# Will this change to a Trainium2 kernel pass its check?

The kernel runs 3 model parts in a row (falcon3, mt5d, qwen306) on the 8 cores of one Trainium2 chip. It is written with Tile and Bass and kept as a source tree under src/, which a build step joins into one file. The check builds it, runs it in the instruction-level simulator with the race detector on, and compares the outputs with a reference. The source before the change passes.

## The change

~~~diff
--- a/src/common/consts.py
+++ b/src/common/consts.py
@@ -30,8 +30,8 @@
         self.rows = take("rows", [R + 2, 256], BF16)
         self.cols = take("cols", [128, 4, R + 2], F32)
         self.table = k.nc.inline_tensor(per_core_table(), "t_core")
-        self.first = (self.gap, self.ident_f, self.ident, self.ones_f, self.ones, self.causal, self.turn, self.pair, self.key_at, self.eps)
-        self.second = (self.ident_f, self.ident, self.ones_f, self.rows, self.cols)
+        self.all = (self.gap, self.ident_f, self.ident, self.ones_f, self.ones, self.causal, self.turn, self.pair,
+                    self.key_at, self.eps, self.rows, self.cols)
         self.at, at = {}, 0
         for name, n in ROWS:
             self.at[name] = (at, at + n)
--- a/src/common/exchange.py
+++ b/src/common/exchange.py
@@ -21,14 +21,6 @@
         self.send(dst, src, block, repeat=pattern)
     def scatter(self, dst, src, pattern, block=False):
         self.send(dst, src, block, rearrange=pattern)
-    def to_pair(self, dst, slot, src):
-        sem = self.free.pop(0)
-        for arm in self.tc.SwitchCoreId([mybir.EngineType.Pool], n=ARMS):
-            rank = arm.logical % 8
-            for target in (rank, rank ^ 1):
-                to = core_of(arm, target)
-                self.cc.remote_dma(slot(rank % 2), src, remote_sem=sem, pid=to.pnc, routing_id=to.rid, dma_engine_mask=route(arm, rank, target))
-            self.cc.wait_inc(sem, sum(route(arm, r, rank).bit_count() for r in (rank, rank ^ 1)), acquire=[dst])
     def to_first(self, dst, slot, src):
         sem = self.free.pop(0)
         for arm in self.tc.SwitchCoreId([mybir.EngineType.Pool], n=ARMS):
--- a/src/common/shards.py
+++ b/src/common/shards.py
@@ -1,9 +1,10 @@
 ALL = ("core_a", "core_b", "hbm")
+KV = ("core_a", "core_b")
 QUARTER = ("core_b", "hbm")
 HALF = ("core_a",)
 def spec():
     falcon3 = {
-        "falcon3_w_q": (None, ALL), "falcon3_w_k": (None, ALL), "falcon3_w_v": (None, ALL),
+        "falcon3_w_q": (None, ALL), "falcon3_w_k": (None, KV), "falcon3_w_v": (None, KV),
         "falcon3_w_o": (None, ALL), "falcon3_g_m": (ALL,),
         "falcon3_w_gate": (None, ALL), "falcon3_w_up": (None, ALL), "falcon3_w_down": (ALL, None),
     }
--- a/src/falcon3/attention.py
+++ b/src/falcon3/attention.py
@@ -34,7 +34,7 @@
     o = k.bank[4 + t]
     for d in range(2):
         for j in range(t + 1):
-            mm = k.pe.matmul(o[:, 128 * d:128 * d + 128], p.v[:, j, 128 * d:128 * d + 128], p.pT[t][:, j, :], start=j == 0, stop=j == t)
+            mm = k.pe.matmul(o[:, 128 * d:128 * d + 128], p.v[:, j, d::2], p.pT[t][:, j, :], start=j == 0, stop=j == t)
     k.A.wait(k.P.up(mm))
     return k.A.up(k.act.copy(p.mix[t][:], o[:, 0:256]))
 def start(k):
@@ -47,7 +47,7 @@
     k.section.finish(mixed(k, 0, p.rows[0]), p.mix[0])
     k.section.uses("P", p.p[0], p.pT[0])
     k.section.finish(p.rows[1], p.p[1])
-    k.section.uses("VA", *k.bank[0:3], k.bank[4])
+    k.section.uses("VA", *k.bank[0:3], k.bank[4], k.bank[6], k.bank[7])
 def second(k):
     p = k.f
     k.section.finish(mixed(k, 1, p.rows[1]), p.mix[1])
--- a/src/falcon3/front.py
+++ b/src/falcon3/front.py
@@ -56,70 +56,57 @@
         for t in range(2):
             last = k.dve.tensor_tensor(out[:, t::2], b[:, 256 * i + 128 * t:256 * i + 128 * t + 128], p.rbc[:, t::2], ALU.mult)
     p.turn_ready = k.V.up(last)
-def project_q(k, h):
+def project(k, name, bank, h):
     p = k.f
-    k.P.wait(p.w_in["q"][h])
+    w = getattr(p, "w" + name)
+    k.P.wait(p.w_in[name][h])
     for j in range(8 * h, 8 * h + 8):
+        k.P.wait(p.xT_in[j // 4])
         for m in range(2):
-            mm = k.pe.matmul(k.bank[4][:, 256 * m:256 * m + 256], p.wq[:, j, 128 * m:128 * m + 128], p.xT[:, j, :],
+            mm = k.pe.matmul(k.bank[bank][:, 256 * m:256 * m + 256], w[:, j, 128 * m:128 * m + 128], p.xT[:, j, :],
                              start=j == 0 and m == 0, stop=j == 15, skip_group_check=True)
     return k.P.up(mm)
-def halves(k):
+def project_v(k, h):
     p = k.f
-    for j in range(16):
-        k.P.wait(p.w_in["k"][j // 8], p.xT_in[j // 4])
-        mm = k.pe.matmul(k.bank[5][:, 0:256], p.wk[:, j, :], p.xT[:, j, :], start=j == 0, stop=j == 15)
-    k.V.wait(k.P.up(mm))
-    k.section.finish(k.V.up(k.dve.tensor_copy(p.k_half[:], k.bank[5][:, 0:256])), p.k_half, k.bank[5])
-    for j in range(16):
-        k.P.wait(p.w_in["v"][j // 8])
+    k.P.wait(p.w_in["v"][h])
+    for j in range(8 * h, 8 * h + 8):
         for t in range(2):
-            mm = k.pe.matmul(k.bank[6][:, 128 * t:128 * t + 128], p.xT[:, j, 128 * t:128 * t + 128], p.wv[:, j, :],
+            mm = k.pe.matmul(k.bank[6][:, 256 * t:256 * t + 256], p.xT[:, j, 128 * t:128 * t + 128], p.wv[:, j, :],
                              start=j == 0 and t == 0, stop=j == 15, skip_group_check=True)
-    k.A.wait(k.P.up(mm))
-    k.section.finish(k.A.up(k.act.copy(p.v_half[:], k.bank[6][:, 0:256])), p.v_half, k.bank[6])
-def send_halves(k):
+    return k.P.up(mm)
+def turn(k, bank, out, full):
     p = k.f
-    for name in "kv":
-        dst, src = getattr(p, name + "_pair"), getattr(p, name + "_half")
-        k.x.to_pair(dst[:], lambda i: dst[:, i, :], src[:])
-def turn(k, src, out, full):
-    p = k.f
+    b = k.bank[bank][:].rearrange("p (h n) -> p h n", h=2)
     k.V.wait(full, p.turn_ready)
-    k.dve.tensor_tensor(p.t1[:], src, p.cos[:].unsqueeze(1).to_broadcast([128, 2, 256]), ALU.mult)
-    both = k.V.up(k.dve.tensor_tensor(p.t2[:], src, p.sin[:].unsqueeze(1).to_broadcast([128, 2, 256]), ALU.mult))
+    k.dve.tensor_tensor(p.t1[:], b, p.cos[:].unsqueeze(1).to_broadcast([128, 2, 256]), ALU.mult)
+    both = k.V.up(k.dve.tensor_tensor(p.t2[:], b, p.sin[:].unsqueeze(1).to_broadcast([128, 2, 256]), ALU.mult))
     k.V.wait(both)
     k.dve.tensor_tensor(out[:, 0, :], p.t1[:, 0, :], p.t2[:, 1, :], ALU.subtract)
     done = k.V.up(k.dve.tensor_tensor(out[:, 1, :], p.t1[:, 1, :], p.t2[:, 0, :], ALU.add))
     k.V.wait(done)
     return done
-def first(k):
-    p, s = k.f, k.section
+def run(k, between):
+    p = k.f
     warm(k, 7, 5)
     transpose_x(k)
     token_factors(k)
-    halves(k)
-    project_q(k, 0)
-    s.uses("P", p.x_rows, p.wk, p.wv, p.wq, p.xT, k.bank[4])
-    s.uses("VA", p.x_rows, p.small, p.junk, *k.bank[0:4], k.bank[7])
-def second(k, then):
-    p, s = k.f, k.section
+    project(k, "q", 4, 0)
+    project(k, "k", 5, 0)
+    q = project(k, "q", 4, 1)
     turn_tables(k)
-    k.c.turn_cols(k, k.bank[0], None)
-    then((k.P, k.P.n))
-    q = project_q(k, 1)
-    p.k_in = turn(k, p.k_pair[:], p.k, None)
-    p.q_in = turn(k, k.bank[4][:].rearrange("p (h n) -> p h n", h=2), p.q, q)
-    s.uses("V", p.k_pair, p.k)
-    s.uses("P", p.xT, p.wq, p.diag, p.cos_rows, p.sin_rows)
-    s.uses("VA", p.small, p.rbc, p.t1, p.t2, p.cos, p.sin, p.q, k.bank[2], k.bank[3], k.bank[4], k.bank[7])
-def third(k):
-    p, s = k.f, k.section
-    v = p.v_pair[:].rearrange("p d (t n) -> p t d n", t=2)
+    k.c.turn_cols(k, k.bank[0], p.xT_in[0])
+    kk = project(k, "k", 5, 1)
+    p.q_in = turn(k, 4, p.q, q)
+    p.k_in = turn(k, 5, p.k, kk)
+    project_v(k, 0)
+    between(k)
+    k.A.wait(project_v(k, 1))
     for t in range(2):
-        last = k.act.activation(p.v[:, t, :].rearrange("p (d n) -> p d n", d=2), v[:, t], ACT.Copy, scale=p.small[:, t:t + 1])
-    p.v_in = k.A.up(last)
-    s.finish(p.v_in, p.v, p.v_pair)
-    s.uses("P", p.k, p.q)
-    s.uses("VA", p.small)
+        v = k.act.activation(p.v[:, t, :], k.bank[6][:, 256 * t:256 * t + 256], ACT.Copy, scale=p.small[:, t:t + 1])
+    p.v_in = k.A.up(v)
+    s = k.section
+    s.finish(p.k_in, k.bank[5])
+    s.finish(p.v_in, p.v)
+    s.uses("P", p.x_rows, p.xT, p.wq, p.wk, p.wv, p.diag, p.cos_rows, p.sin_rows, p.q, p.k)
+    s.uses("VA", p.x_rows, p.small, p.rbc, p.t1, p.t2, p.cos, p.sin, p.junk)
 
--- a/src/falcon3/load.py
+++ b/src/falcon3/load.py
@@ -9,11 +9,12 @@
 def qkv(k):
     p = k.f
     p.w_in = {"q": [], "k": [], "v": []}
-    for n in "kvq":
+    for names in ("qk", "v"):
         for h in range(2):
-            w = getattr(p, "w" + n)
-            src = k.ins["falcon3_w_" + n].rearrange("(p kt) n -> p kt n", kt=16)
-            p.w_in[n].append(k.w.load(w, w[:, 8 * h:8 * h + 8, :], src[:, 8 * h:8 * h + 8, :]))
+            for n in names:
+                w = getattr(p, "w" + n)
+                src = k.ins["falcon3_w_" + n].rearrange("(p kt) n -> p kt n", kt=16)
+                p.w_in[n].append(k.w.load(w, w[:, 8 * h:8 * h + 8, :], src[:, 8 * h:8 * h + 8, :]))
 def gain(k):
     p, b = k.f, k.batch[0]
     b.load(p.gain_raw, p.gain_raw[:], k.ins["falcon3_g_a"].rearrange("(p kt) -> p kt", p=128))
@@ -26,9 +27,8 @@
         b.load(dst, dst[:], k.ins[name].rearrange("(p t) d -> p t d", t=2))
 def wo(k):
     w = k.f.wo
-    src = k.ins["falcon3_w_o"].rearrange("(k p) n -> p k n", p=128)
     for h in range(2):
-        k.w.load(w, w[:, 8 * h:8 * h + 8, :], src[:, 8 * h:8 * h + 8, :])
+        k.w.load(w, *paired(k, w[:, 8 * h:8 * h + 8, :], "falcon3_w_o", 4 * h, 4 * h + 4))
 def gate_up(k, group, which="gate up"):
     p = k.f
     for n in which.split():
--- a/src/falcon3/plan.py
+++ b/src/falcon3/plan.py
@@ -8,7 +8,7 @@
         A = a.region("A")
         self.x_rows = A.take("f_x_rows", [128, 2, 2048], BF16, EARLY)
         self.xT = A.take("f_xT", [128, 16, 256], BF16, EARLY)
-        self.wq, self.wk, self.wv = (A.take(f"f_w{n}", [128, 16, 256 if n == "q" else 128], BF16, EARLY) for n in "qkv")
+        self.wq, self.wk, self.wv = (A.take(f"f_w{n}", [128, 16, 256], BF16, EARLY) for n in "qkv")
         self.wo = A.take("f_wo", [128, 16, 256], BF16, (F_FRONT, F_WO2))
         B = a.region("B0"), a.region("B1")
         self.gate, self.up = ([r.take(f"f_{n}{g}", [128, 4, 1024], BF16, (F_FRONT, F_FFN)) for g in range(4)] for r, n in zip(B, ("gate", "up")))
@@ -18,11 +18,6 @@
         self.x1_all = [E.take(f"f_x1_all{t}", [128, 8, 256], BF16, (F_WO, F_FFN2)) for t in range(2)]
         self.x1_own = E.take("f_x1_own", [128, 8, 64], BF16, (F_WO2, M_SELF))
         self.ssq_all = E.take("f_ssq_all", [8, 256], F32, (F_WO, F_FFN))
-        P = a.region("E", 16, 2)
-        self.k_pair = P.take("f_k_pair", [128, 2, 256], BF16, EARLY)
-        self.v_pair = P.take("f_v_pair", [128, 2, 256], BF16, EARLY)
-        P = a.region("S", 17, 1)
-        self.k_half, self.v_half = (P.take(f"f_{n}_half", [128, 256], BF16, EARLY) for n in "kv")
         E = a.region("E", 0)
         self.part_in = [E.take(f"f_part_in{i}", [128, 8, n], BF16, (F_DOWN, M_SELF)) for i, n in enumerate((192, 320))]
         E = a.region("E", 8)
--- a/src/qwen306/ffn.py
+++ b/src/qwen306/ffn.py
@@ -1,3 +1,4 @@
+from src.common.arena import BF16
 from src.common.kernel import ACT, ALU
 from src.common.products import added, columns, plain
 def parts(k, w, src, depth, bank, out, after, loaded):
@@ -36,13 +37,14 @@
     p, c = k.q, k.c
     k.P.wait(total_in)
     for h in range(2):
-        b = k.bank[banks[h]]
+        b = k.bank[banks[h]].bitcast(BF16)
         for i in range(4):
-            full = k.pe.transpose(b[0:16, 256 * (i // 2) + i % 2:256 * (i // 2) + i % 2 + 255:2], p.y2T[:, 4 * h + i, :], c.ident_f[:])
+            full = k.pe.transpose(b[0:16, 128 * i:128 * i + 128], p.y2T[:, 4 * h + i, :], c.ident[:])
         line, copy = (k.A, k.act.copy) if h else (k.V, k.dve.tensor_copy)
         line.wait(k.P.up(full))
-        line.up(copy(p.y2r[:, 512 * h:512 * h + 512], b[0:16, :]))
-    k.section.uses("P", p.y2T, c.ident_f)
+        dst = p.y2r[:, 512 * h:512 * h + 512].rearrange("p (c n m) -> p c m n", c=2, m=2)
+        line.up(copy(dst, b[0:16, 0:512].rearrange("p (c m n) -> p c m n", c=2, m=2)))
+    k.section.uses("P", p.y2T, c.ident)
     k.section.uses("VA", p.y2r, *(k.bank[i] for i in banks))
 def store(k):
     k.sp.dma_start(out=k.outs[2][:, :], in_=k.q.y2r[:])
--- a/src/qwen306/plan.py
+++ b/src/qwen306/plan.py
@@ -44,6 +44,6 @@
         self.act = E.take("q_act", [128, 48], F32, live)
         self.hid = E.take("q_hid", [128, 3, 16], BF16, live)
         S = a.region("S", 8, 5)
-        self.y2T = S.take("q_y2T", [128, 8, 16], F32, (Q_FFN, Q_OUT))
+        self.y2T = S.take("q_y2T", [128, 8, 16], BF16, (Q_FFN, Q_OUT))
         self.y2r = S.take("q_y2r", [16, 1024], BF16, (Q_FFN, Q_OUT))
 
--- a/src/schedule.py
+++ b/src/schedule.py
@@ -22,21 +22,14 @@
         k.c.load(k)
         k.c.load_core(k)
         load.qkv(k)
+        load.wo(k)
+        load.gate_up(k, 0)
         k.c.make_rest(k)
-        front.first(k)
-        k.section.uses("PVAG", *k.c.first)
-    front.send_halves(k)
-    with Section(k):
-        front.second(k, lambda mark: (k.w.hold(mark), load.wo(k), load.gate_up(k, 0)))
-        k.section.uses("PVA", *k.c.second)
-    with Section(k):
-        front.third(k)
-        attention.start(k)
+        front.run(k, attention.start)
         front.own_x(k)
         warm(k, 7, 2)
         attention.first(k)
-        k.section.uses("P", p.x_rows, k.c.ident)
-        k.section.uses("V", k.c.causal)
+        k.section.uses("PVAG", *k.c.all)
     attention.send(k, 0)
     with Section(k):
         attention.second(k)
@@ -165,7 +158,7 @@
         warm(k, 7, 3)
         hid = q_ffn.hidden(k, 6, 0, lambda: tables(k, SILU))
         q_ffn.parts(k, p.down, p.hid, 3, 2, p.part[1], hid, p.w_in["down"])
-        warm(k, 7, 12)
+        warm(k, 7, 8)
     k.x.to_first(p.sum2[:], lambda r: p.sum2[:, r, :], p.part[1][:])
     with Section(k):
         y2 = q_ffn.total(k, p.sum2, 3, p.y2T)
@@ -180,8 +173,8 @@
     m.norm = Columns(k, 6, 32, 768, m.sq, m.hg, m.r)
     q.norm = Columns(k, 8, 16, 1024, q.sq, q.hg, q.r)
     k.turner = cache.Turner(k)
-    into = (f.k_pair, f.v_pair, *f.mix_all, *f.x1_all, f.ssq_all, f.x1_own, *f.part_in, m.k_all, *m.v_all, m.ck_all, m.cv_all, m.h_all, m.part_in, m.next_in, q.sum1, q.sum2)
-    k.x = Exchange(k, 24, [t[:] for t in into] + [t[:, :] for t in (k.y0_all, k.y1_all, k.tail_all)])
+    into = (*f.mix_all, *f.x1_all, f.ssq_all, f.x1_own, *f.part_in, m.k_all, *m.v_all, m.ck_all, m.cv_all, m.h_all, m.part_in, m.next_in, q.sum1, q.sum2)
+    k.x = Exchange(k, 22, [t[:] for t in into] + [t[:, :] for t in (k.y0_all, k.y1_all, k.tail_all)])
     with tc.manual_schedule():
         falcon3(k)
         mt5d(k)
~~~

## Review

The diff replaces the exchanged key and value halves by full projections in front.py and merges three sections into one. Starting from that hunk: which waits, banks and engines do transpose_x, token_factors and turn_tables use before the new run, and what does the old halves wait for?

~~~text
$ cat -n src/falcon3/front.py | sed -n '1,80p'
1	from src.common import norms
2	from src.common.arena import BF16
3	from src.common.kernel import ACT, ALU, ds
4	from src.common.warm import warm
5	from src.falcon3.config import DIM
6	def transpose_x(k):
7	    p, c = k.f, k.c
8	    p.xT_in, free = [], {}
9	    for i in range(8):
10	        t, q = i // 4, i % 4
11	        b = k.bank[q].bitcast(BF16)
12	        k.P.wait(p.x_in[t], c.ident_in, free.get(q))
13	        for m in range(4):
14	            full = k.pe.transpose(b[:, 128 * m:128 * m + 128], p.x_rows[:, t, 4 * q + m::16], c.ident[:])
15	        full = k.P.up(full)
16	        out = p.xT[:, 4 * q:4 * q + 4, 128 * t:128 * t + 128]
17	        if i % 2 == 0:
18	            k.V.wait(full, p.gain_in)
19	            gain = p.gain[:, 4 * q:4 * q + 4].unsqueeze(2).to_broadcast([128, 4, 128])
20	            free[q] = k.V.up(k.dve.tensor_tensor(out, b[:, 0:512].rearrange("p (m n) -> p m n", m=4), gain, ALU.mult))
21	        else:
22	            k.A.wait(full, p.gain_in)
23	            for m in range(4):
24	                last = k.act.activation(out[:, m, :], b[:, 128 * m:128 * m + 128], ACT.Copy, scale=p.gain[:, 4 * q + m:4 * q + m + 1])
25	            free[q] = k.A.up(last)
26	        if t:
27	            p.xT_in.append(free[q])
28	def own_x(k):
29	    p = k.f
30	    b = k.bank[3].bitcast(BF16)
31	    for m in range(2):
32	        for t in range(2):
33	            full = k.pe.transpose(b[:, 256 * m + 128 * t:256 * m + 128 * t + 128], p.x_rows[:, t, ds(k.rank * 256 + m, 128, 2)], k.c.ident[:])
34	    k.A.wait(k.P.up(full))
35	    p.own_done = k.A.up(k.act.copy(p.x_ownT[:], b[:, 0:512].rearrange("p (m n) -> p m n", m=2)))
36	    k.section.finish(p.own_done, p.x_ownT, k.bank[3])
37	def token_factors(k):
38	    p, ssq = k.f, None
39	    k.A.wait(k.c.ones_in)
40	    for t in range(2):
41	        k.A.wait(p.x_in[t], ssq)
42	        ssq = k.A.up(k.act.activation(p.junk[:], p.x_rows[:, t, :], ACT.Square, accum_out=p.small[:, t:t + 1]))
43	    p.factors_in = norms.rsqrt(k, p.small[:, 0:2], p.small[:, 0:2], DIM, ssq)
44	def turn_tables(k):
45	    p, c = k.f, k.c
46	    k.P.wait(c.ones_in, p.xT_in[2])
47	    for t, bank in enumerate((7, 2)):
48	        rows = norms.across(k, p.rbc[:, 128 * t:128 * t + 128], p.small[:, t:t + 1], p.diag, k.bank[bank], t, p.factors_in)
49	    b = k.bank[3].bitcast(BF16)
50	    k.P.wait(c.rows_in, p.xT_in[3])
51	    for i, src in enumerate((p.cos_rows, p.sin_rows)):
52	        for t in range(2):
53	            full = k.pe.transpose(b[:, 256 * i + 128 * t:256 * i + 128 * t + 128], src[:, t, :], c.ident[:])
54	    k.V.wait(k.P.up(full), rows)
55	    for i, out in enumerate((p.cos, p.sin)):
56	        for t in range(2):
57	            last = k.dve.tensor_tensor(out[:, t::2], b[:, 256 * i + 128 * t:256 * i + 128 * t + 128], p.rbc[:, t::2], ALU.mult)
58	    p.turn_ready = k.V.up(last)
59	def project_q(k, h):
60	    p = k.f
61	    k.P.wait(p.w_in["q"][h])
62	    for j in range(8 * h, 8 * h + 8):
63	        for m in range(2):
64	            mm = k.pe.matmul(k.bank[4][:, 256 * m:256 * m + 256], p.wq[:, j, 128 * m:128 * m + 128], p.xT[:, j, :],
65	                             start=j == 0 and m == 0, stop=j == 15, skip_group_check=True)
66	    return k.P.up(mm)
67	def halves(k):
68	    p = k.f
69	    for j in range(16):
70	        k.P.wait(p.w_in["k"][j // 8], p.xT_in[j // 4])
71	        mm = k.pe.matmul(k.bank[5][:, 0:256], p.wk[:, j, :], p.xT[:, j, :], start=j == 0, stop=j == 15)
72	    k.V.wait(k.P.up(mm))
73	    k.section.finish(k.V.up(k.dve.tensor_copy(p.k_half[:], k.bank[5][:, 0:256])), p.k_half, k.bank[5])
74	    for j in range(16):
75	        k.P.wait(p.w_in["v"][j // 8])
76	        for t in range(2):
77	            mm = k.pe.matmul(k.bank[6][:, 128 * t:128 * t + 128], p.xT[:, j, 128 * t:128 * t + 128], p.wv[:, j, :],
78	                             start=j == 0 and t == 0, stop=j == 15, skip_group_check=True)
79	    k.A.wait(k.P.up(mm))
80	    k.section.finish(k.A.up(k.act.copy(p.v_half[:], k.bank[6][:, 0:256])), p.v_half, k.bank[6])
~~~

The printed lines show transpose_x cycling banks 0 to 3 with free[q], turn_tables taking banks 7, 2 and 3, and the old halves using banks 5 and 6. The diff passes attention.start into run and changes the value stride in mixed. From the attention.py hunk: which banks, tiles and waits do scores, mixed, start and first use?

~~~text
$ cat -n src/falcon3/attention.py | sed -n '1,78p'
1	from src.common.arena import BF16
2	from src.common.kernel import ACT, ALU, X
3	from src.falcon3.config import SCALE
4	def scores(k, t):
5	    p, c = k.f, k.c
6	    n = 128 * (t + 1)
7	    b = k.bank[t]
8	    k.P.wait(p.q_in, p.k_in)
9	    for d in range(2):
10	        mm = k.pe.matmul(b[:, 0:n], p.q[:, d, 128 * t:128 * t + 128], p.k[:, d, 0:n], start=d == 0, stop=d == 1)
11	    m = p.small[:, 4 + 4 * t:5 + 4 * t]
12	    k.V.wait(k.P.up(mm))
13	    k.V.wait(k.V.up(k.dve.tensor_tensor(p.s[t][:, 0:n], b[:, 0:n], c.causal[:, 256 - n:256], ALU.add)))
14	    k.V.wait(k.V.up(k.dve.reduce_max(m, p.s[t][:, 0:n], X)))
15	    k.A.wait(k.V.up(k.dve.tensor_scalar(m, m, -SCALE, None, ALU.mult)))
16	    r = p.small[:, 5 + 4 * t:6 + 4 * t]
17	    return k.A.up(k.act.activation(p.p[t][:, 0:n], p.s[t][:, 0:n], ACT.Exp, bias=m, scale=SCALE, accum_out=r))
18	def weigh(k, t, exps):
19	    p = k.f
20	    n = 128 * (t + 1)
21	    r = p.small[:, 5 + 4 * t:6 + 4 * t]
22	    k.V.wait(exps)
23	    k.V.wait(k.V.up(k.dve.reciprocal(r, r)))
24	    return k.V.up(k.dve.tensor_scalar(p.p[t][:, 0:n], p.p[t][:, 0:n], r, None, ALU.mult))
25	def mixed(k, t, rows):
26	    p, c = k.f, k.c
27	    b = k.bank[2 + t].bitcast(BF16)
28	    k.P.wait(rows)
29	    for j in range(t + 1):
30	        full = k.pe.transpose(b[:, 128 * j:128 * j + 128], p.p[t][:, 128 * j:128 * j + 128], c.ident[:])
31	    k.V.wait(k.P.up(full))
32	    turned = k.V.up(k.dve.tensor_copy(p.pT[t][:, 0:t + 1, :], b[:, 0:128 * (t + 1)].rearrange("p (j n) -> p j n", n=128)))
33	    k.P.wait(turned, p.v_in)
34	    o = k.bank[4 + t]
35	    for d in range(2):
36	        for j in range(t + 1):
37	            mm = k.pe.matmul(o[:, 128 * d:128 * d + 128], p.v[:, j, 128 * d:128 * d + 128], p.pT[t][:, j, :], start=j == 0, stop=j == t)
38	    k.A.wait(k.P.up(mm))
39	    return k.A.up(k.act.copy(p.mix[t][:], o[:, 0:256]))
40	def start(k):
41	    p = k.f
42	    p.exps = [scores(k, t) for t in range(2)]
43	    k.section.uses("A", *p.s)
44	def first(k):
45	    p = k.f
46	    p.rows = [weigh(k, t, p.exps[t]) for t in range(2)]
47	    k.section.finish(mixed(k, 0, p.rows[0]), p.mix[0])
48	    k.section.uses("P", p.p[0], p.pT[0])
49	    k.section.finish(p.rows[1], p.p[1])
50	    k.section.uses("VA", *k.bank[0:3], k.bank[4])
51	def second(k):
52	    p = k.f
53	    k.section.finish(mixed(k, 1, p.rows[1]), p.mix[1])
54	    k.section.uses("P", p.p[1], p.pT[1], p.v, k.c.ident)
55	    k.section.uses("VA", k.bank[3], k.bank[5])
56	def send(k, t):
57	    k.x.gather(k.f.mix_all[t][:], k.f.mix[t][:], "R p f -> S p R f")
~~~

Scores write banks 0 and 1 after q_in and k_in, and mixed writes banks 2+t and 4+t, so bank 0 rests on who last reads it in turn_cols. The diff calls c.turn_cols with xT_in[0] where None stood, and merges the constant tuples. In consts.py: which engine reads bank 0, what is waited, and who sets ident_in, ones_in and rows_in?

~~~text
$ cat -n src/common/consts.py | sed -n '14,93p'
14	        t[c, :, 1] = float(c == 0)
15	    return t
16	class Consts:
17	    def __init__(self, k):
18	        region = k.arena.region("K")
19	        take = lambda name, shape, dtype: region.take("c_" + name, shape, dtype, LIFE)
20	        self.gap = take("gap", [128, 128], F32)
21	        self.ident_f, self.ident = take("ident_f", [128, 128], F32), take("ident", [128, 128], BF16)
22	        self.ones_f, self.ones = take("ones_f", [128, 128], F32), take("ones", [128, 128], BF16)
23	        self.causal = take("causal", [128, 256], F32)
24	        self.turn = take("turn", [128, 128], F32)
25	        self.pair = take("pair", [128, 16], F32)
26	        self.zero = take("zero", [128, 512], BF16)
27	        self.core = take("core", [128, 2], F32)
28	        self.key_at = take("key_at", [128, 192], F32)
29	        self.eps = take("eps", [128, 1], F32)
30	        self.rows = take("rows", [R + 2, 256], BF16)
31	        self.cols = take("cols", [128, 4, R + 2], F32)
32	        self.table = k.nc.inline_tensor(per_core_table(), "t_core")
33	        self.first = (self.gap, self.ident_f, self.ident, self.ones_f, self.ones, self.causal, self.turn, self.pair, self.key_at, self.eps)
34	        self.second = (self.ident_f, self.ident, self.ones_f, self.rows, self.cols)
35	        self.at, at = {}, 0
36	        for name, n in ROWS:
37	            self.at[name] = (at, at + n)
38	            at += n
39	    def col(self, name):
40	        lo, hi = self.at[name]
41	        return self.cols[:, 0:2, lo:hi].rearrange("p m r -> p r m")
42	    def head(self, i, j):
43	        return self.cols[:, 2 + j, R + i:R + i + 1]
44	    def load(self, k):
45	        b, ins = k.batch[1], k.ins
46	        for name, n in ROWS:
47	            lo, hi = self.at[name]
48	            b.load(self.rows, self.rows[lo:hi, :], ins[name].rearrange("(r n) -> r n", r=n))
49	        for j, (gain, part) in enumerate((("qwen306_g_qn", "qwen306_cos"), ("qwen306_g_kn", "qwen306_sin"))):
50	            b.load(self.rows, self.rows[R:R + 1, 128 * j:128 * j + 128], ins[gain].rearrange("(r n) -> r n", r=1))
51	            for h in (0, 64):
52	                b.load(self.rows, self.rows[R + 1:R + 2, 128 * j + h:128 * j + h + 64], ins[part][:, :])
53	        self.rows_in = b.close()
54	    def load_core(self, k):
55	        b = k.batch[2]
56	        b.load(self.core, self.core[:], self.table[ds(k.pool.partition_id(), 1), :, :].rearrange("c p n -> (c p) n"))
57	        self.core_in = b.close()
58	    def make(self, k):
59	        line, g, v = k.G, k.pool, k.dve
60	        gap = line.up(g.iota(self.gap[:], [[1, 128]], base=0, channel_multiplier=-1, allow_small_or_imprecise_dtypes=True))
61	        k.V.wait(gap)
62	        v.tensor_scalar(self.ident[:], self.gap[:], 0.0, None, ALU.is_equal)
63	        self.ident_in = k.V.up(v.tensor_scalar(self.ident_f[:], self.gap[:], 0.0, None, ALU.is_equal))
64	        self.zero_in = line.up(g.memset(self.zero[:], 0.0))
65	        g.memset(self.ones_f[:], 1.0)
66	        g.memset(self.ones[:], 1.0)
67	        self.ones_in = line.up(g.memset(self.eps[:], EPS))
68	        g.memset(self.causal[:, 0:128], 0.0)
69	        self.iotas = line.up(g.iota(self.key_at[:], [[1, 192]], base=0, channel_multiplier=0, allow_small_or_imprecise_dtypes=True))
70	        for q in range(4):
71	            rows = self.pair[32 * q:32 * q + 32, :]
72	            k.G.wait(self.iotas)
73	            self.iotas = line.up(g.iota(rows, [[-2, 16]], base=8 * q, channel_multiplier=1, allow_small_or_imprecise_dtypes=True))
74	    def turn_cols(self, k, bank, free):
75	        k.P.wait(self.rows_in, self.ident_in, free)
76	        b, n = bank.bitcast(BF16), R + 2
77	        views = (self.rows[:, 0::2], self.rows[:, 1::2], self.rows[:, 0:128], self.rows[:, 128:256])
78	        for i, view in enumerate(views):
79	            full = k.pe.transpose(b[:, n * i:n * i + n], view, self.ident[0:n, 0:n])
80	        k.V.wait(k.P.up(full))
81	        self.cols_in = k.V.up(k.dve.tensor_copy(self.cols[:], b[:, 0:4 * n].rearrange("p (i n) -> p i n", i=4)))
82	        k.section.uses("V", bank)
83	    def make_rest(self, k):
84	        v = k.dve
85	        k.V.wait(self.iotas)
86	        v.tensor_scalar(self.causal[:, 128:256], self.gap[:], 0.0, NEG, ALU.is_gt, ALU.mult)
87	        minus = k.V.up(v.tensor_scalar(self.turn[:], self.gap[:], -64.0, -1.0, ALU.is_equal, ALU.mult))
88	        k.V.wait(minus)
89	        v.scalar_tensor_tensor(self.turn[:], self.gap[:], 64.0, self.turn[:], ALU.is_equal, ALU.add)
90	        square = k.V.up(v.tensor_scalar(self.pair[:], self.pair[:], -0.5, None, ALU.add))
91	        k.V.wait(square)
92	        square = k.V.up(v.tensor_tensor(self.pair[:], self.pair[:], self.pair[:], ALU.mult))
93	        k.V.wait(square)
~~~

Bank 0 is read at line 81 on the vector line, so q_in, raised later on that line, covers scores' write to bank 0; that hazard closes. The diff drops k.w.hold and merges sections with uses and finish. Where are Section, uses, finish, hold, load, wait, up, paired, warm and the arena's take and region defined?

~~~text
$ grep -rnE 'class |def (uses|finish|hold|load|wait|up|paired|warm|region|take|close|across|rsqrt|route|make|enter|__exit__|__enter__)\b|\.hold\(|paired\(' src
src/schedule.py:30:        front.second(k, lambda mark: (k.w.hold(mark), load.wo(k), load.gate_up(k, 0)))
src/schedule.py:56:        k.w.hold(warm(k, 4, 23))
src/schedule.py:80:        k.w.hold(k.f.tile_in[9])
src/qwen306/plan.py:3:class Plan:
src/qwen306/cache.py:2:class Turner:
src/qwen306/load.py:1:def paired(k, name, source):
src/qwen306/load.py:18:        paired(k, n, "w_" + n[1:])
src/qwen306/load.py:23:    paired(k, "gate", "w_gate")
src/qwen306/load.py:24:    paired(k, "up", "w_up")
src/common/warm.py:1:def warm(k, bank, count):
src/common/arena.py:11:class Arena:
src/common/arena.py:26:    def region(self, name, at=0.0, size=None):
src/common/arena.py:32:class Region:
src/common/arena.py:35:    def take(self, name, shape, dtype, live):
src/common/lines.py:1:class Counter:
src/common/lines.py:5:    def up(self, ins, by=1):
src/common/lines.py:9:class Line(Counter):
src/common/lines.py:13:    def wait(self, *marks):
src/common/lines.py:21:class Section:
src/common/lines.py:24:    def __enter__(self):
src/common/lines.py:31:    def finish(self, mark, *tensors):
src/common/lines.py:34:    def uses(self, engines, *tensors):
src/common/lines.py:37:    def __exit__(self, *exc):
src/common/stream.py:3:class Stream:
src/common/stream.py:8:    def load(self, tensor, dst, src):
src/common/stream.py:17:    def hold(self, *marks):
src/common/stream.py:27:class Batch:
src/common/stream.py:30:    def load(self, tensor, dst, src):
src/common/stream.py:33:    def close(self):
src/common/consts.py:16:class Consts:
src/common/consts.py:44:    def load(self, k):
src/common/consts.py:58:    def make(self, k):
src/common/exchange.py:8:def route(arm, source, target):
src/common/exchange.py:10:class Exchange:
src/common/exchange.py:40:    def close(self):
src/common/norms.py:3:def rsqrt(k, out, total, dim, after):
src/common/norms.py:7:def across(k, out, col, diag, bank, t, after):
src/common/norms.py:15:class Columns:
src/common/kernel.py:10:class Kernel:
src/mt5d/plan.py:3:class Plan:
(55 lines in all)
~~~

The grep placed Section, finish, uses and wait in src/common/lines.py at lines 13 to 34, hold and load in src/common/stream.py, and stopped before src/falcon3, so paired for falcon3 is still unread. Starting with lines.py, since the merged sections lean on it: what does section exit wait for, and how are marks of finish and uses kept?

~~~text
$ cat -n src/common/lines.py | sed -n '1,60p'
1	class Counter:
2	    def __init__(self, k, name):
3	        self.sem, self.n, self.base = k.tc.alloc_semaphore(name), 0, 0
4	        k.counters.append(self)
5	    def up(self, ins, by=1):
6	        ins.then_inc(self.sem, by)
7	        self.n += by
8	        return self, self.n
9	class Line(Counter):
10	    def __init__(self, k, eng, name):
11	        super().__init__(k, name)
12	        self.eng, self.seen, self.name = eng, {}, name
13	    def wait(self, *marks):
14	        for m in marks:
15	            if m is None:
16	                continue
17	            who, n = m
18	            if n > who.base and n > self.seen.get(who, 0):
19	                self.eng.wait_ge(who.sem, n - who.base)
20	                self.seen[who] = n
21	class Section:
22	    def __init__(self, k):
23	        self.k, self.done, self.rest = k, {}, {}
24	    def __enter__(self):
25	        for c in self.k.counters:
26	            c.base = c.n
27	        self.body = self.k.tc.tile_critical(done=self.done)
28	        self.body.__enter__()
29	        self.k.section = self
30	        return self
31	    def finish(self, mark, *tensors):
32	        who, n = mark
33	        self.done.setdefault((who.sem, n - who.base), []).extend(t[:] for t in tensors)
34	    def uses(self, engines, *tensors):
35	        for t in tensors:
36	            self.rest.setdefault(id(t), (t, set()))[1].update(engines)
37	    def __exit__(self, *exc):
38	        if exc[0] is None:
39	            for c in self.k.counters:
40	                if c.n > c.base:
41	                    self.finish((c, c.n))
42	            for t, engines in self.rest.values():
43	                lines = [getattr(self.k, e) for e in engines]
44	                lines = [c for c in lines if c.n > c.base]
45	                assert lines, f"no engine of {engines} has a mark here: {t.name}"
46	                for c in lines:
47	                    self.finish((c, c.n), t)
48	        self.k.section = None
49	        return self.body.__exit__(*exc)
~~~

The lines showed that exit adds the last mark of each counter that has a mark in the section, and of each engine named by uses that has one, so the merged tuples under P, V, A and G are held to the last marks. The diff removes k.w.hold from before load.wo. In stream.py: what do load and hold count and wait for, and can more loads in one section collide on a semaphore?

~~~text
$ cat -n src/common/stream.py | sed -n '1,45p'
1	from src.common.lines import Counter
2	DEPTH = 6
3	class Stream:
4	    def __init__(self, k):
5	        self.k, self.line = k, k.S
6	        self.slots = [Counter(k, f"w{i}") for i in range(DEPTH)]
7	        self.depth, self.marks = 4, []
8	    def load(self, tensor, dst, src):
9	        slot = self.slots[len(self.marks) % DEPTH]
10	        self.line.wait((slot, slot.n))
11	        if len(self.marks) >= self.depth:
12	            self.line.wait(self.marks[-self.depth])
13	        mark = slot.up(self.line.eng.dma_start(out=dst, in_=src), 16)
14	        self.marks.append(mark)
15	        self.k.section.finish(mark, tensor)
16	        return mark
17	    def hold(self, *marks):
18	        self.line.wait(*marks)
19	    def hold_sent(self, tensor):
20	        sp = self.line.eng
21	        sp.clobber_nop([sp.lower_ap(tensor[:])])
22	        self.k.section.uses("P", tensor)
23	    def hold_for(self, *tensors):
24	        sp = self.line.eng
25	        sp.keepalive_nop([sp.lower_ap(t[:]) for t in tensors])
26	        self.k.section.uses("P", *tensors)
27	class Batch:
28	    def __init__(self, k, name, engine):
29	        self.k, self.count, self.tensors, self.engine = k, Counter(k, name), {}, engine
30	    def load(self, tensor, dst, src):
31	        self.count.up(self.engine.dma_start(out=dst, in_=src), 16)
32	        self.tensors[id(tensor)] = tensor
33	    def close(self):
34	        mark = (self.count, self.count.n)
35	        self.k.section.finish(mark, *self.tensors.values())
36	        return mark
~~~

The diff calls paired in src/falcon3/load.py for the output weights and strides the value by d::2 in mixed. In load.py: what row does paired put in each chunk of wo, what does gain, cos and sin loading look like, and what does the diff's 4*h argument select?

~~~text
$ cat -n src/falcon3/load.py | sed -n '1,60p'
1	def x(k):
2	    p = k.f
3	    src = k.ins["falcon3_x"].rearrange("(t p) d -> p t d", p=128)
4	    p.x_in = [k.w.load(p.x_rows, p.x_rows[:, t, :], src[:, t, :]) for t in range(2)]
5	def paired(k, tensor, name, lo, hi):
6	    src = k.ins[name].rearrange("(c p m) n -> p c (m n)", p=128, m=2)
7	    dst = tensor.rearrange("p (c m) n -> p c (m n)", m=2)
8	    return dst, src[:, lo:hi]
9	def qkv(k):
10	    p = k.f
11	    p.w_in = {"q": [], "k": [], "v": []}
12	    for n in "kvq":
13	        for h in range(2):
14	            w = getattr(p, "w" + n)
15	            src = k.ins["falcon3_w_" + n].rearrange("(p kt) n -> p kt n", kt=16)
16	            p.w_in[n].append(k.w.load(w, w[:, 8 * h:8 * h + 8, :], src[:, 8 * h:8 * h + 8, :]))
17	def gain(k):
18	    p, b = k.f, k.batch[0]
19	    b.load(p.gain_raw, p.gain_raw[:], k.ins["falcon3_g_a"].rearrange("(p kt) -> p kt", p=128))
20	    k.V.wait(b.close())
21	    p.gain_in = k.V.up(k.dve.tensor_copy(p.gain[:], p.gain_raw[:]))
22	    k.section.uses("VA", p.gain, p.gain_raw)
23	def turn_rows(k):
24	    p, b = k.f, k.batch[1]
25	    for dst, name in ((p.cos_rows, "falcon3_cos"), (p.sin_rows, "falcon3_sin")):
26	        b.load(dst, dst[:], k.ins[name].rearrange("(p t) d -> p t d", t=2))
27	def wo(k):
28	    w = k.f.wo
29	    src = k.ins["falcon3_w_o"].rearrange("(k p) n -> p k n", p=128)
30	    for h in range(2):
31	        k.w.load(w, w[:, 8 * h:8 * h + 8, :], src[:, 8 * h:8 * h + 8, :])
32	def gate_up(k, group, which="gate up"):
33	    p = k.f
34	    for n in which.split():
35	        w = getattr(p, n)[group]
36	        p.ffn_in.setdefault(group, []).append(k.w.load(w, *paired(k, w[:], "falcon3_w_" + n, 2 * group, 2 * group + 2)))
37	def down(k):
38	    src = k.ins["falcon3_w_down"].rearrange("(k p) n -> p k n", p=128)
39	    k.f.down_in = [k.w.load(k.f.down, k.f.down[:, j, :], src[:, j, :]) for j in range(8)]
~~~

The stream waits for its slot's last count before reuse, so counts stay distinct, and paired puts row 256c+2p+m in chunk 2c+m, which matches the columns d::2 of mixed. The diff doubles f_wk and f_wv in region A. In plan.py: which tiles lie in A, S and E with which live ranges, and what does EARLY span?

~~~text
$ cat -n src/falcon3/plan.py | sed -n '1,62p'
1	from src.common.arena import BF16, F32
2	from src.common.stages import F_ATT, F_DOWN, F_DOWN2, F_FFN, F_FFN2, F_FRONT, F_WO, F_WO2, M_QKV, M_SELF
3	EARLY = (F_FRONT, F_FRONT)
4	class Plan:
5	    def __init__(self, a):
6	        self.tile_in = {}
7	        self.ffn_in = {}
8	        A = a.region("A")
9	        self.x_rows = A.take("f_x_rows", [128, 2, 2048], BF16, EARLY)
10	        self.xT = A.take("f_xT", [128, 16, 256], BF16, EARLY)
11	        self.wq, self.wk, self.wv = (A.take(f"f_w{n}", [128, 16, 256 if n == "q" else 128], BF16, EARLY) for n in "qkv")
12	        self.wo = A.take("f_wo", [128, 16, 256], BF16, (F_FRONT, F_WO2))
13	        B = a.region("B0"), a.region("B1")
14	        self.gate, self.up = ([r.take(f"f_{n}{g}", [128, 4, 1024], BF16, (F_FRONT, F_FFN)) for g in range(4)] for r, n in zip(B, ("gate", "up")))
15	        self.down = a.region("C").take("f_down", [128, 8, 2048], BF16, (F_FRONT, M_QKV))
16	        E = a.region("E")
17	        self.mix_all = [E.take(f"f_mix_all{t}", [128, 8, 256], BF16, (F_ATT, F_WO2)) for t in range(2)]
18	        self.x1_all = [E.take(f"f_x1_all{t}", [128, 8, 256], BF16, (F_WO, F_FFN2)) for t in range(2)]
19	        self.x1_own = E.take("f_x1_own", [128, 8, 64], BF16, (F_WO2, M_SELF))
20	        self.ssq_all = E.take("f_ssq_all", [8, 256], F32, (F_WO, F_FFN))
21	        P = a.region("E", 16, 2)
22	        self.k_pair = P.take("f_k_pair", [128, 2, 256], BF16, EARLY)
23	        self.v_pair = P.take("f_v_pair", [128, 2, 256], BF16, EARLY)
24	        P = a.region("S", 17, 1)
25	        self.k_half, self.v_half = (P.take(f"f_{n}_half", [128, 256], BF16, EARLY) for n in "kv")
26	        E = a.region("E", 0)
27	        self.part_in = [E.take(f"f_part_in{i}", [128, 8, n], BF16, (F_DOWN, M_SELF)) for i, n in enumerate((192, 320))]
28	        E = a.region("E", 8)
29	        self.part = [E.take(f"f_part{i}", [128, 8, n], BF16, (F_DOWN, M_SELF)) for i, n in enumerate((192, 320))]
30	        self.junk = a.region("E", 8).take("f_junk", [128, 2048], BF16, EARLY)
31	        S = a.region("S", 0, 8)
32	        self.q, self.k, self.v = (S.take(f"f_{n}", [128, 2, 256], BF16, (F_FRONT, F_ATT)) for n in "qkv")
33	        self.mix = [S.take(f"f_mix{t}", [128, 256], BF16, (F_ATT, F_WO2)) for t in range(2)]
34	        self.x_ownT = S.take("f_x_ownT", [128, 2, 256], BF16, (F_FRONT, F_WO2))
35	        self.rbc = S.take("f_rbc", [128, 256], F32, (F_FRONT, F_FFN2))
36	        self.small = S.take("f_small", [128, 16], F32, (F_FRONT, F_FFN))
37	        F = a.region("S", 8, 9)
38	        self.t1, self.t2 = (F.take(f"f_t{i}", [128, 2, 256], F32, EARLY) for i in (1, 2))
39	        self.cos, self.sin = (F.take(f"f_{n}", [128, 256], F32, EARLY) for n in ("cos", "sin"))
40	        self.cos_rows, self.sin_rows = (F.take(f"f_{n}_rows", [128, 2, 128], BF16, EARLY) for n in ("cos", "sin"))
41	        self.diag = F.take("f_diag", [128, 2, 128], F32, EARLY)
42	        self.gain, self.gain_raw = F.take("f_gain", [128, 16], F32, EARLY), F.take("f_gain_raw", [128, 16], BF16, EARLY)
43	        W = a.region("S", 8, 8)
44	        self.x1f = [W.take(f"f_x1f{t}", [128, 2, 128], F32, (F_WO, F_FFN)) for t in range(2)]
45	        self.x1g = [W.take(f"f_x1g{t}", [128, 256], BF16, (F_WO, F_FFN)) for t in range(2)]
46	        self.sq = [W.take(f"f_sq{t}", [128, 256], BF16, (F_WO, F_WO2)) for t in range(2)]
47	        self.x1b = W.take("f_x1b", [128, 8, 64], BF16, (F_WO, F_FFN))
48	        self.ssq = W.take("f_ssq", [1, 256], F32, (F_WO, F_FFN))
49	        self.diag2 = W.take("f_diag2", [128, 2, 128], F32, (F_WO, F_FFN))
50	        T = a.region("S", 17, 4)
51	        self.s = [T.take(f"f_s{t}", [128, 256], F32, (F_ATT, F_ATT)) for t in range(2)]
52	        self.p = [T.take(f"f_p{t}", [128, 256], BF16, (F_ATT, F_ATT)) for t in range(2)]
53	        self.pT = [T.take(f"f_pT{t}", [128, 2, 128], BF16, (F_ATT, F_ATT)) for t in range(2)]
54	        self.hid = a.region("S", 0).take("f_hid", [128, 8, 256], BF16, (F_FFN, M_QKV))
55	        self.act = [a.region("S", 4 + 3 * t).take(f"f_act{t}", [128, 256], F32, (F_FFN, F_FFN2)) for t in range(2)]
56	        self.glu = [a.region("S", 16 + 2 * t).take(f"f_glu{t}", [128, 2, 256], F32, (F_FFN, F_FFN2)) for t in range(2)]
57	        Y = a.region("S", 8, 5)
58	        self.y0T = Y.take("f_y0T", [128, 16, 32], BF16, (F_DOWN, M_SELF))
59	        self.y0r = Y.take("f_y0r", [32, 2048], BF16, (F_DOWN, M_SELF))
~~~

The grep placed Arena, region and take in src/common/arena.py from line 11, and the diff frees the E and S slices while doubling two tiles in region A. In arena.py: how large is region A, how does take place tiles by live range, and what does it do when a region is full?

~~~text
$ cat -n src/common/arena.py | sed -n '1,60p'
1	from concourse import mybir
2	KIB = 1024
3	REGIONS = {"K": 7, "A": 48, "B0": 32, "B1": 32, "C": 32, "D": 15, "E": 18, "S": 21, "X": 2.5}
4	F32, BF16 = mybir.dt.float32, mybir.dt.bfloat16
5	SIZE = {F32: 4, BF16: 2}
6	def row_bytes(shape, dtype):
7	    size = SIZE[dtype]
8	    for n in shape[1:]:
9	        size *= n
10	    return size
11	class Arena:
12	    def __init__(self, nc):
13	        self.nc, self.total = nc, int(sum(REGIONS.values()) * KIB)
14	        self.base = -(-nc._sbuf_addr_for_side(None) // 32) * 32
15	        self.slab = nc.alloc_sbuf_tensor("slab", [128, self.total], mybir.dt.uint8)
16	        self.taken = []
17	        self.bank = [nc.alloc_psum_tensor(f"bank{i}", [128, 512], F32) for i in range(8)]
18	    def place(self, name, shape, dtype, at, live):
19	        end = at + row_bytes(shape, dtype)
20	        assert at % 32 == 0 and end <= self.total, (name, at, end)
21	        for other, lo, hi, span in self.taken:
22	            apart = at >= hi or end <= lo or live[0] > span[1] or span[0] > live[1]
23	            assert apart, f"{name} {at}..{end} {live} meets {other} {lo}..{hi} {span}"
24	        self.taken.append((name, at, end, live))
25	        return self.nc.alloc_sbuf_tensor_at(name, list(shape), dtype, offset=self.base + at)
26	    def region(self, name, at=0.0, size=None):
27	        names = list(REGIONS)
28	        start = int(sum(REGIONS[n] for n in names[:names.index(name)]) * KIB)
29	        end = start + int(REGIONS[name] * KIB)
30	        at = start + int(at * KIB)
31	        return Region(self, at, end if size is None else at + int(size * KIB))
32	class Region:
33	    def __init__(self, arena, at, end):
34	        self.arena, self.at, self.end = arena, at, end
35	    def take(self, name, shape, dtype, live):
36	        t = self.arena.place(name, shape, dtype, self.at, live)
37	        self.at += -(-row_bytes(shape, dtype) // 32) * 32
38	        assert self.at <= self.end, f"{name}: region over by {self.at - self.end}"
39	        return t
~~~

The schedule.py hunk moves load.wo and load.gate_up ahead of make_rest and shortens a warm. In schedule.py: what stands before front.run in the section, and what declares its tiles?

~~~text
$ cat -n src/schedule.py | sed -n '1,75p'
1	from src.common.consts import Consts
2	from src.common.exchange import Exchange
3	from src.common.kernel import Kernel
4	from src.common.lines import Section
5	from src.common.norms import Columns
6	from src.common.warm import warm
7	from src.falcon3 import attention, down, ffn, front, load, plan, reduce, wo
8	from src.mt5d import attention as m_attention, cross, ffn as m_ffn, load as m_load, memory, out, plan as m_plan, qkv, reduce as m_reduce
9	from src.qwen306 import attention as q_attention, cache, ffn as q_ffn, load as q_load, plan as q_plan, qkv as q_qkv
10	LN_EXP, SILU, GELU = "natural_log_exp_and_others", "silu_and_others", "gelu_apprx_tanh_and_others"
11	def tables(k, name):
12	    k.act.preload_act_table_set(name)
13	def falcon3(k):
14	    p = k.f
15	    with Section(k):
16	        tables(k, LN_EXP)
17	        k.rank = k.pe.partition_id()
18	        load.x(k)
19	        k.c.make(k)
20	        load.gain(k)
21	        load.turn_rows(k)
22	        k.c.load(k)
23	        k.c.load_core(k)
24	        load.qkv(k)
25	        k.c.make_rest(k)
26	        front.first(k)
27	        k.section.uses("PVAG", *k.c.first)
28	    front.send_halves(k)
29	    with Section(k):
30	        front.second(k, lambda mark: (k.w.hold(mark), load.wo(k), load.gate_up(k, 0)))
31	        k.section.uses("PVA", *k.c.second)
32	    with Section(k):
33	        front.third(k)
34	        attention.start(k)
35	        front.own_x(k)
36	        warm(k, 7, 2)
37	        attention.first(k)
38	        k.section.uses("P", p.x_rows, k.c.ident)
39	        k.section.uses("V", k.c.causal)
40	    attention.send(k, 0)
41	    with Section(k):
42	        attention.second(k)
43	    attention.send(k, 1)
44	    with Section(k):
45	        warm(k, 4, 14)
46	    for t in range(2):
47	        with Section(k):
48	            if t == 0:
49	                k.w.hold_sent(p.mix[1])
50	                load.gate_up(k, 1, "gate")
51	            wo.run(k, t)
52	        wo.send(k, t)
53	    with Section(k):
54	        wo.squares(k)
55	        wo.residual(k)
56	        k.w.hold(warm(k, 4, 23))
57	        load.gate_up(k, 1, "up")
58	    wo.send_squares(k)
59	    wo.send_residual(k)
60	    with Section(k):
61	        ffn.start(k, 0)
62	    with Section(k):
63	        ffn.start(k, 1)
64	        k.w.depth = 6
65	        for group in (2, 3):
66	            load.gate_up(k, group)
67	        load.down(k)
68	        m_load.first(k, "kvq")
69	        m_load.memory(k)
70	        m_load.second(k)
71	        ffn.finish(k, lambda: tables(k, SILU))
72	        down.first(k)
73	        down.product(k, (4, 5))
74	    down.send(k, 0)
75	def mt5d(k):
~~~

Region A now holds six tiles of 8 KiB in 48 KiB, wo moves to 40..48 KiB, and lines 21 to 23 of arena.py refuse tiles that meet while live. The diff also removes the pair tiles and narrows q_y2T. Who else lies in region A, who writes y2T, what still names removed tiles, and how are exchange semaphores allotted and across ordered?

~~~text
$ grep -rnE 'region\("A"|region\([a-z]|y2T|_pair\b|[kv]_half|\.free\b|diag\[|def total|c\.(first|second)\b' src
src/schedule.py:27:        k.section.uses("PVAG", *k.c.first)
src/schedule.py:31:        k.section.uses("PVA", *k.c.second)
src/schedule.py:171:        y2 = q_ffn.total(k, p.sum2, 3, p.y2T)
src/schedule.py:183:    into = (f.k_pair, f.v_pair, *f.mix_all, *f.x1_all, f.ssq_all, f.x1_own, *f.part_in, m.k_all, *m.v_all, m.ck_all, m.cv_all, m.h_all, m.part_in, m.next_in, q.sum1, q.sum2)
src/qwen306/plan.py:15:        A = a.region("A")
src/qwen306/plan.py:47:        self.y2T = S.take("q_y2T", [128, 8, 16], F32, (Q_FFN, Q_OUT))
src/qwen306/ffn.py:12:def total(k, parts_in, bank, out):
src/qwen306/ffn.py:41:            full = k.pe.transpose(b[0:16, 256 * (i // 2) + i % 2:256 * (i // 2) + i % 2 + 255:2], p.y2T[:, 4 * h + i, :], c.ident_f[:])
src/qwen306/ffn.py:45:    k.section.uses("P", p.y2T, c.ident_f)
src/common/arena.py:26:    def region(self, name, at=0.0, size=None):
src/common/exchange.py:15:        self.free = list(self.cc.sems)
src/common/exchange.py:17:        sem = self.free.pop(0)
src/common/exchange.py:24:    def to_pair(self, dst, slot, src):
src/common/exchange.py:25:        sem = self.free.pop(0)
src/common/exchange.py:33:        sem = self.free.pop(0)
src/common/norms.py:10:    d = k.V.up(k.dve.tensor_scalar(diag[:, t, :], c.ident_f[:], col, None, ALU.mult))
src/common/norms.py:12:    mm = k.P.up(k.pe.matmul(bank[:, 0:128], c.ones_f[:], diag[:, t, :], start=True, stop=True))
src/mt5d/plan.py:19:        A = a.region("A")
src/falcon3/front.py:73:    k.section.finish(k.V.up(k.dve.tensor_copy(p.k_half[:], k.bank[5][:, 0:256])), p.k_half, k.bank[5])
src/falcon3/front.py:80:    k.section.finish(k.A.up(k.act.copy(p.v_half[:], k.bank[6][:, 0:256])), p.v_half, k.bank[6])
src/falcon3/front.py:84:        dst, src = getattr(p, name + "_pair"), getattr(p, name + "_half")
src/falcon3/front.py:85:        k.x.to_pair(dst[:], lambda i: dst[:, i, :], src[:])
src/falcon3/front.py:111:    p.k_in = turn(k, p.k_pair[:], p.k, None)
src/falcon3/front.py:113:    s.uses("V", p.k_pair, p.k)
src/falcon3/front.py:118:    v = p.v_pair[:].rearrange("p d (t n) -> p t d n", t=2)
src/falcon3/front.py:122:    s.finish(p.v_in, p.v, p.v_pair)
src/falcon3/plan.py:8:        A = a.region("A")
src/falcon3/plan.py:22:        self.k_pair = P.take("f_k_pair", [128, 2, 256], BF16, EARLY)
src/falcon3/plan.py:23:        self.v_pair = P.take("f_v_pair", [128, 2, 256], BF16, EARLY)
src/falcon3/plan.py:25:        self.k_half, self.v_half = (P.take(f"f_{n}_half", [128, 256], BF16, EARLY) for n in "kv")
~~~

The grep showed removed names only in hunks that the diff rewrites, semaphores popped one per send, and across fed by a vector write; it did not show total's body or who lies at A 40..48 KiB. What does total write into its out argument, which tiles do the two other A regions take, with which live ranges, and in what stage order?

~~~text
$ grep -rnE 'added\(|parts_in|tensor_[a-z]+\(out\b|A\.take|F_FRONT.*F_ATT.*F_WO|A = a\.region|live =|^ +(hidden|stage)' src
src/qwen306/plan.py:15:        A = a.region("A")
src/qwen306/plan.py:17:        self.wq = A.take("q_wq", [128, 8, 256], BF16, late)
src/qwen306/plan.py:18:        self.wk = A.take("q_wk", [128, 8, 128], BF16, late)
src/qwen306/plan.py:19:        self.wv = A.take("q_wv", [128, 8, 128], BF16, late)
src/qwen306/plan.py:20:        self.wo = A.take("q_wo", [128, 2, 1024], BF16, late)
src/qwen306/plan.py:21:        self.down = A.take("q_down", [128, 3, 1024], BF16, late)
src/qwen306/plan.py:23:        live = (M_CO, Q_OUT)
src/qwen306/ffn.py:12:def total(k, parts_in, bank, out):
src/qwen306/ffn.py:15:    k.V.wait(added(k, b, lambda s: parts_in[:, s, :], 128), p.x_in)
src/qwen306/ffn.py:16:    k.section.uses("P", parts_in, k.c.ident)
src/qwen306/ffn.py:18:    return k.V.up(k.dve.tensor_tensor(out[:], b[:, 0:128].rearrange("p (i n) -> p i n", i=8), p.x[:], ALU.add))
src/qwen306/qkv.py:7:    k.V.wait(added(k, b, lambda s: k.m.next_in[:, s, :], 96))
src/common/stages.py:1:F_FRONT, F_ATT, F_WO, F_WO2, F_FFN, F_FFN2, F_DOWN, F_DOWN2 = range(8)
src/common/tokens.py:10:            k.dve.tensor_copy(out[:, :, at:at + n], src)
src/common/products.py:10:def added(k, bank, parts, width, last=None):
src/common/norms.py:26:        self.ready = k.V.up(k.dve.tensor_tensor(out[:].rearrange(split, m=2), x.rearrange(split, m=2), wide, ALU.mult))
src/common/norms.py:57:        return k.V.up(k.dve.tensor_tensor(out, self.gained[:, :, 0:m], wide, ALU.mult))
src/mt5d/reduce.py:7:    k.V.wait(added(k, b, lambda s: p.part_in[:, s, :], 144))
src/mt5d/plan.py:19:        A = a.region("A")
src/mt5d/plan.py:21:            setattr(self, n, A.take("m_" + n, [128, 6, 768], BF16, (F_FFN, last)))
src/mt5d/plan.py:33:        live = (F_DOWN2, Q_ATT)
src/mt5d/qkv.py:18:    return k.V.up(k.dve.tensor_tensor(out, b, k.m.r[:, 0:n].unsqueeze(1).to_broadcast([128, 6, n]), ALU.mult))
src/falcon3/reduce.py:9:    line.wait(added(k, b, lambda s: p.part_in[i][:, s, :], n, x1))
src/falcon3/front.py:20:            free[q] = k.V.up(k.dve.tensor_tensor(out, b[:, 0:512].rearrange("p (m n) -> p m n", m=4), gain, ALU.mult))
src/falcon3/front.py:57:            last = k.dve.tensor_tensor(out[:, t::2], b[:, 256 * i + 128 * t:256 * i + 128 * t + 128], p.rbc[:, t::2], ALU.mult)
src/falcon3/front.py:92:    k.dve.tensor_tensor(out[:, 0, :], p.t1[:, 0, :], p.t2[:, 1, :], ALU.subtract)
src/falcon3/front.py:93:    done = k.V.up(k.dve.tensor_tensor(out[:, 1, :], p.t1[:, 1, :], p.t2[:, 0, :], ALU.add))
src/falcon3/plan.py:8:        A = a.region("A")
src/falcon3/plan.py:9:        self.x_rows = A.take("f_x_rows", [128, 2, 2048], BF16, EARLY)
src/falcon3/plan.py:10:        self.xT = A.take("f_xT", [128, 16, 256], BF16, EARLY)
src/falcon3/plan.py:11:        self.wq, self.wk, self.wv = (A.take(f"f_w{n}", [128, 16, 256 if n == "q" else 128], BF16, EARLY) for n in "qkv")
src/falcon3/plan.py:12:        self.wo = A.take("f_wo", [128, 16, 256], BF16, (F_FRONT, F_WO2))
~~~

The grep showed total writing out once by one add, the m_ tiles of line 21 living from F_FFN, after F_WO2, and the stage order; it did not show the value of late for the q_ tiles. Ordering and banks close on the lines read, while rsqrt's engine, the Exchange body and late stay open. Does the changed kernel pass the check?

## Verdict

1. The change replaces exchanged key and value halves by full projections, merges three sections, and strides values.
2. Banks: scores write banks 0 and 1 after q_in and k_in; turn_cols reads bank 0 on V (consts.py:81) before them. Bank 1's A reader is covered by the new xT_in waits. The tables in bank 3 and q in bank 4 are read on V before q_in (front.py:54-58, the diff's turn), and V waits at front.py:54 for the mark that across returned for bank 2 (front.py:48); bank 5 leaves by finish at k_in.
3. Lost section ends: transpose_x puts both t of a chunk on one engine, so xT_in covers both. V waits turn_ready; t1 and t2 reuse waits done. The value scale reads small after factors_in through V and P (norms.py:10-12).
4. Layout: d::2 yields row 256c+2p+m in chunk 2c+m, as paired loads it (load.py:5-8). The w_k order over (core_a, core_b) likely matches rank // 2.
5. Memory: six 8 KiB tiles fill A's 48 KiB; wo ends at F_WO2, the m_ tiles start at F_FFN. The q_ span late was not read.
6. Stream slots wait for their own count (stream.py:10), so dropping hold opens no count.
7. y2T is written by one add (ffn.py:18), so bf16 likely rounds once; the transposed order matches.
8. Open, weighed small: rsqrt's engine, late, Exchange's opening handshake. The heaviest risk, bank reuse in the merged section, closes.

Forecast: passes.

## The check

~~~text
tile_stack_falcon3_mt5d_qwen306.py: 41 modules, 1756 lines
Relative error of output 0 in the simulator: 4.502e-03
Relative error of output 1 in the simulator: 7.207e-03
Relative error of output 2 in the simulator: 7.343e-03
1 passed
~~~

## What the pass rests on

The changed kernel passed, with output errors from 4.502e-03 to 7.343e-03, so the forecast held. In the diff, project waits on xT_in before each chunk, where halves did so before at front.py:70; transpose_x writes the second token half on V or A. Does the check name f_xT when that one wait is taken out?

The wait on p.xT_in in project holds PE's reads of f_xT until V or A has written both token halves of a chunk. PE's earlier free[q] waits in transpose_x (front.py:12) cover the first halves, written at i below 4. The second halves, at i from 4 to 7, have no other wait ahead of project for q, half 0, since turn_tables waits for xT_in[2] and xT_in[3] later. Without it, the matmuls and those writes are unordered, even if the weight loads likely delay PE long enough for right values.

~~~diff
--- a/src/falcon3/front.py
+++ b/src/falcon3/front.py
@@ -61,7 +61,6 @@
     w = getattr(p, "w" + name)
     k.P.wait(p.w_in[name][h])
     for j in range(8 * h, 8 * h + 8):
-        k.P.wait(p.xT_in[j // 4])
         for m in range(2):
             mm = k.pe.matmul(k.bank[bank][:, 256 * m:256 * m + 256], w[:, j, 128 * m:128 * m + 128], p.xT[:, j, :],
                              start=j == 0 and m == 0, stop=j == 15, skip_group_check=True)
~~~

The build should pass and the run likely stops with a RaceCondition on f_xT, between a PE matmul read in project and a write by V or A in transpose_x for the second token half.

~~~text
tile_stack_falcon3_mt5d_qwen306.py: 41 modules, 1755 lines
E   concourse.bass_interp.WorkerRaceCondition: Worker process crashed during simulation: 1 (exit code 1), 2 (exit code 1), 3 (exit code 1), 4 (exit code 1), 5 (exit code 1), 6 (exit code 1), 7 (exit code 1), 8 (exit code 1)
E   Worker 1 raised bass_rust.RaceCondition: Single-core race (core 0)
E   READ(timed_kernel/f_xT_109) without proper synchronization with prior op WRITE(timed_kernel/f_xT_109) which is DVE instruction #12, but this READ is only synchronized with DVE instructions through #11.
E   Prior Instruction I-396 : DVE TensorTensor wait:S[pe]>=6 out=[dt.bfloat16@timed_kernel/f_xT_109_set+128:[[4096, 128], [256, 4], [1, 128]]] in=[dt.bfloat16@bank0_set:[[1024, 128], [1, 512]], dt.float32@timed_kernel/f_gain_149_set:[[16, 128], [1, 4], [0, 128]]] op=AluOpType.mult  update:S[dve]++1 layer=timed_kernel
E   Current Instruction I-435 :  PE Matmult wait:S[w2]>=16 out=[dt.float32@bank4_set:[[512, 128], [1, 256]]] in=[dt.bfloat16@timed_kernel/f_xT_109_set:[[4096, 128], [1, 256]], dt.bfloat16@timed_kernel/f_wq_110_set:[[4096, 128], [1, 128]]] start_tensor_calc=True stop_tensor_calc=False tile_size=(128, 128) tile_position=(0, 0)  layer=timed_kernel
E   Prior WRITE AP: PhysicalAccessPattern(ap=[[4096, 128], [256, 4], [1, 128]], offset=128, dtype=dt.bfloat16, dynamic_ap_info=None, memref='timed_kernel/f_xT_109', memsetref='timed_kernel/f_xT_109_set', shape_register=None, bass_ap=None)
E   Current READ AP: PhysicalAccessPattern(ap=[[4096, 128], [1, 256]], offset=0, dtype=dt.bfloat16, dynamic_ap_info=None, memref='timed_kernel/f_xT_109', memsetref='timed_kernel/f_xT_109_set', shape_register=None, bass_ap=None)
E   Shadow view of prior WRITE:110
E   Shadow view of current READ:121
E   Prior Instruction Traceback:
E     File "test_sim_stack_falcon3_mt5d_qwen306.py", line 1161, in test_tile_stack_falcon3_mt5d_qwen306
E       _rtest()
E     File "test_sim_stack_falcon3_mt5d_qwen306.py", line 867, in test_tile_stack_falcon3_mt5d_qwen306
E       _ret = tile_stack_falcon3_mt5d_qwen306_kernel(tc, ins, outs)
E     File "src/main.py:6, in tile_stack_falcon3_mt5d_qwen306_kernel
E       schedule__run(tc, ins, outs)
E     File "src/schedule.py:179, in schedule__run
E       schedule__falcon3(k)
E     File "src/schedule.py:28, in schedule__falcon3
E       falcon3_front__run(k, falcon3_attention__start)
E     File "src/falcon3/front.py:90, in falcon3_front__run
E       falcon3_front__transpose_x(k)
E     File "src/falcon3/front.py:20, in falcon3_front__transpose_x
E       free[q] = k.V.up(k.dve.tensor_tensor(out, b[:, 0:512].rearrange("p (m n) -> p m n", m=4), gain, common_kernel__ALU.mult))
E   Current Instruction Traceback:
E     File "test_sim_stack_falcon3_mt5d_qwen306.py", line 1161, in test_tile_stack_falcon3_mt5d_qwen306
E       _rtest()
E     File "test_sim_stack_falcon3_mt5d_qwen306.py", line 867, in test_tile_stack_falcon3_mt5d_qwen306
E       _ret = tile_stack_falcon3_mt5d_qwen306_kernel(tc, ins, outs)
E     File "src/main.py:6, in tile_stack_falcon3_mt5d_qwen306_kernel
E       schedule__run(tc, ins, outs)
E     File "src/schedule.py:179, in schedule__run
E       schedule__falcon3(k)
E     File "src/schedule.py:28, in schedule__falcon3
E       falcon3_front__run(k, falcon3_attention__start)
E     File "src/falcon3/front.py:92, in falcon3_front__run
E       falcon3_front__project(k, "q", 4, 0)
E     File "src/falcon3/front.py:65, in falcon3_front__project
E       mm = k.pe.matmul(k.bank[bank][:, 256 * m:256 * m + 256], w[:, j, 128 * m:128 * m + 128], p.xT[:, j, :],
E   caused by RuntimeError: in instruction I-435: OpDebugInfo(OpDebugInfoData { op_name: None, tensorizer_id: None, filename: Some("tile_stack_falcon3_mt5d_qwen306.py"), lineno: Some(610), bass_funcname: Some("falcon3_front__project"), kernel_name: Some("test_tile_stack_falcon3_mt5d_qwen306:timed_kernel"), 
E   (The other workers' errors are in this exception's `raised`, and on stderr.)
1 failed
~~~

## Why

In src/falcon3/front.py, transpose_x writes f_xT on the vector and scalar lines, and the new project waits on PE for p.xT_in[j // 4] before the matmuls of each chunk; project_v has no such wait and follows them on PE. With that one wait removed, all eight workers crashed, and worker 1 raised RaceCondition: the first q matmul, I-435, waited for w2 at 16 but was synchronized with DVE only through instruction 11, while DVE instruction 12 wrote the second token half of chunks 0 to 3. The runs isolate this wait alone, not the bank reuse, the merged sections or the d::2 value order. In both passing versions, PE waited for a chunk's xT_in ahead of the first projection matmul that reads the chunk; with that wait removed, the weight wait left the first q matmul's read unordered with the write.

Read before the verdict: src/falcon3/front.py:1-80, src/falcon3/attention.py:1-78, src/common/consts.py:14-93, src/common/lines.py:1-60, src/common/stream.py:1-45, src/falcon3/load.py:1-60, src/falcon3/plan.py:1-62, src/common/arena.py:1-60, src/schedule.py:1-75.
